# Will this change to a Trainium2 kernel pass its check?

The kernel runs 3 model parts in a row (vith, minicpm2, bitnet) on the 8 cores of one Trainium2 chip. It is written with Tile and Bass and kept as a source tree under src/, which a build step joins into one file. The check builds it, runs it in the instruction-level simulator with the race detector on, and compares the outputs with a reference. The source before the change passes.

## The change

~~~diff
--- a/src/common/norm.py
+++ b/src/common/norm.py
@@ -1,6 +1,6 @@
 from src.common.hw import ALU, BF16, CORES, F32, FN
 from src.common.section import wait
-BANK = 2
+BANK, STAT_BANK = 2, 7
 WIDE = 12 * 32
 _LIVES = (("v0", "start", "v_mlp"), ("v1", "start", "v_mlp"), ("ma", "v_mlp", "m_ab"), ("mb", "v_mlp", "b_mlp"), ("mc", "m_ab", "b_attn"), ("b", "m_c", "end"))
 ENTRIES = [
@@ -27,8 +27,8 @@
 def center(k, tag, x, x16, gain, x_at=0, x16_at=0):
     nc, tiles, n = k.nc, x.shape[1], x.shape[2]
     sq, xg = (flat(k.sb[f"nm_{kind}_{tag}"], tiles, n) for kind in ("sq", "xg"))
-    mean = k.bank(BANK, 128, n)
-    wait(nc.tensor, k.act, x16_at)
+    mean = k.bank(STAT_BANK, 128, n)
+    wait(nc.tensor, k.dve, x16_at)
     v = column_sums(k, mean, x16, range(tiles))
     wait(nc.vector, k.dve, x_at)
     wait(nc.vector, k.pe, v)
@@ -37,7 +37,7 @@
     v = k.act.mark(nc.scalar.activation(sq, xg, FN.Square))
     wait(nc.vector, k.act, v)
     k.dve.mark(nc.vector.tensor_tensor(xg, xg, along(gain, n), op=ALU.mult))
-    k.finish(pe=[BANK, "ones", *k.named(x16)], dve=[BANK, f"nm_xg_{tag}", *k.named(x, gain)], act=[f"nm_sq_{tag}", f"nm_xg_{tag}"])
+    k.finish(pe=[STAT_BANK, "ones", *k.named(x16)], dve=[STAT_BANK, f"nm_xg_{tag}", *k.named(x, gain)], act=[f"nm_sq_{tag}", f"nm_xg_{tag}"])
     yield
     return v
 def runs(tiles_of):
@@ -63,7 +63,7 @@
     nc, n, tiles = k.nc, out.shape[2], out.shape[1]
     have = max(tiles_of) + 1
     sq, xg = flat(k.sb[f"nm_sq_{tag}"], have, n), flat(k.sb[f"nm_xg_{tag}"], tiles, n)
-    row, ps = k.sb[f"nm_row_{tag}"][:, 0:n], k.bank(BANK, 128, n, col0=256)
+    row, ps = k.sb[f"nm_row_{tag}"][:, 0:n], k.bank(STAT_BANK, 128, n, col0=256)
     wait(nc.tensor, k.act, squared)
     v = column_sums(k, ps, sq, tiles_of)
     v = rstd(k, row, ps, 128 * len(tiles_of), v)
@@ -75,6 +75,6 @@
         v = k.dve.mark(nc.vector.tensor_tensor(xg, xg, spread(row, tiles), op=ALU.mult))
         wait(nc.vector, k.dve, v)
         k.dve.mark(nc.vector.tensor_tensor(out, xg, along(bias, n), op=ALU.add))
-    k.finish(pe=[BANK, "ones", f"nm_sq_{tag}"], act=[BANK, "eps", f"nm_row_{tag}"], dve=[f"nm_row_{tag}", f"nm_xg_{tag}", *k.named(out, *([bias] if bias is not None else []))])
+    k.finish(pe=[STAT_BANK, "ones", f"nm_sq_{tag}"], act=[STAT_BANK, "eps", f"nm_row_{tag}"], dve=[f"nm_row_{tag}", f"nm_xg_{tag}", *k.named(out, *([bias] if bias is not None else []))])
     yield
 
--- a/src/common/partial.py
+++ b/src/common/partial.py
@@ -1,6 +1,6 @@
 from src.common.matmul import pipeline
 from src.common.section import wait
-def project(k, part, out, tiles, lhs, rhs, steps, banks, reads):
+def project(k, part, out, tiles, lhs, rhs, steps, banks, reads, every=None):
     nc, w = k.nc, part.width
     view = out.rearrange("p r (t n) -> p r t n", n=w)
     each = min(4, 512 // part.count)
@@ -11,6 +11,6 @@
         wait(engine, k.pe, v)
         dst = view[:, :, cuts[g][0] : cuts[g][-1] + 1, :]
         return line, line.mark(copy(dst, ps.rearrange("p (t r n) -> p r t n", t=len(cuts[g]), n=w)))
-    yield from pipeline(k, groups, banks, take)
+    yield from pipeline(k, groups, banks, take, every)
     k.finish(pe=[*banks, *reads], dve=[*banks, *k.named(out)], act=[*banks, *k.named(out)])
 
--- a/src/common/residual.py
+++ b/src/common/residual.py
@@ -9,14 +9,11 @@
         mm = nc.tensor.matmul(ps, lhsT=k.sb["ident"][:], rhs=rs[:, r, :], start=r == 0, stop=r == CORES - 1)
     v = k.pe.mark(mm)
     wait(nc.vector, k.pe, v)
-    out = x if keep else copy16
-    v = k.dve.mark(nc.vector.scalar_tensor_tensor(out, ps.rearrange("p (t n) -> p t n", n=n), scale, x, op0=ALU.mult, op1=ALU.add))
-    k.finish(pe=[bank, "ident", *k.named(rs)], dve=[bank, *k.named(x, out)])
-    copied = 0
-    if keep and copy16 is not None:
-        wait(nc.scalar, k.dve, v)
-        copied = k.act.mark(nc.scalar.copy(copy16, x))
-        k.finish(act=k.named(x, copy16))
+    x_at = copy_at = 0
+    for out in ([copy16] if copy16 is not None else []) + ([x] if keep else []):
+        v = k.dve.mark(nc.vector.scalar_tensor_tensor(out, ps.rearrange("p (t n) -> p t n", n=n), scale, x, op0=ALU.mult, op1=ALU.add))
+        x_at, copy_at = (v, copy_at) if out is x else (x_at, v)
+    k.finish(pe=[bank, "ident", *k.named(rs)], dve=[bank, *k.named(x, *([copy16] if copy16 is not None else []))])
     yield
-    return v, copied
+    return x_at, copy_at
 
--- a/src/main.py
+++ b/src/main.py
@@ -14,7 +14,7 @@
     nc = tc.nc
     arena = Arena(nc, consts.ENTRIES + vectors.ENTRIES + norm.ENTRIES + vith.ENTRIES + minicpm2.ENTRIES + bitnet.ENTRIES, STAGES)
     k = Kernel(tc, ins, outs, arena)
-    k.dram = {"v_out": nc.dram_tensor("v_out", [512, 1280], BF16), "m_out": nc.dram_tensor("m_out", [512, 1536], BF16)}
+    k.dram = {"v_out": nc.dram_tensor("v_out", [512, 1280], BF16, addr_space="Shared"), "m_out": nc.dram_tensor("m_out", [512, 1536], BF16, addr_space="Shared")}
     receivers = [name for name in arena.sb if name.startswith(RECEIVERS)]
     with tc.manual_schedule(), exchange.opened(k, [*receivers, *k.dram.values()]):
         run(k, Stream(k, vith.LOADS + bitnet.KEYS + minicpm2.LOADS + bitnet.LOADS, STAGES))
--- a/src/minicpm2/mlp.py
+++ b/src/minicpm2/mlp.py
@@ -38,11 +38,11 @@
     k.dve.mark(k.nc.vector.memset(k.sb["m_wo2"][64:128, :], 0.0))
     k.finish(dve=["m_wdown", "m_wo2"])
     yield
-def down(k, part, lo=0, hi=TILES):
+def down(k, part, every=None):
     sb, n = k.sb, part.name
     yield from partial.project(
-        k, part, sb[f"m_part{n}"][:], range(lo, hi),
+        k, part, sb[f"m_part{n}"][:], range(TILES),
         lambda s, m: sb["m_wdown"][:, s, m * 128 : (m + 1) * 128], lambda s: sb[f"m_hid{n}"][:, s, :],
-        HID_TILES, BANKS, ["m_wdown", f"m_hid{n}"],
+        HID_TILES, BANKS, ["m_wdown", f"m_hid{n}"], every,
     )
 
--- a/src/schedule.py
+++ b/src/schedule.py
@@ -45,7 +45,7 @@
     weave(k, "v_down0", v_mlp.down(k, V0), (stream.beside(3), 0, 1))
     v_oproj.share(k, V0)
     weave(k, "v_up1", v_mlp.up(k, V1), (stream.beside(4), 0, 1))
-    weave(k, "v_down1", v_mlp.down(k, V1), (_v0_to_m(k), 0, 1), (stream.beside(2), 0, 1))
+    weave(k, "v_down1", v_mlp.down(k, V1, every=5), (_v0_to_m(k), 0, 1), (stream.beside(2), 0, 1))
     m_norms.share(k, A)
     m_norms.share(k, B)
     v_oproj.share(k, V1)
@@ -66,18 +66,19 @@
     m_norms.share(k, C)
     weave(k, "m_norm2a", m_norms.second(k, A), (m_norms.keep_input(k, C), 2, 1))
     m_norms.share(k, A)
-    weave(k, "m_qkvc", m_qkv.run(k, C), (stream.beside(6), 0, 1))
+    weave(k, "m_qkvc", m_qkv.run(k, C), (v_output.turn(k, V0, (6, 7)), 0, 1), (stream.beside(6), 0, 1))
+    v_output.store(k, V0)
     weave(k, "m_gatea", m_mlp.gate_up(k, A, every=12, lag=1), (m_attention.run(k, C, (0,)), 0, 1))
     weave(k, "m_downa", m_mlp.down(k, A), (m_attention.run(k, C, (1,)), 0, 1))
     m_oproj.share(k, A)
-    weave(k, "m_attnc2", m_attention.run(k, C, (2,)), (v_output.turn(k, V0, (0, 1)), 0, 1))
+    weave(k, "m_attnc2", m_attention.run(k, C, (2,)), (v_output.turn(k, V1, (0, 1)), 0, 1))
+    v_output.store(k, V1)
     k.stage = "m_c"
+    weave(k, "b_first", _a_to_bitnet(k))
+    b_norms.share(k)
     weave(k, "m_oprojc", m_oproj.run(k, C))
     m_oproj.share(k, C)
-    v_output.store(k, V0)
-    weave(k, "b_first", _a_to_bitnet(k))
-    b_norms.share(k)
-    weave(k, "m_attnb0", m_attention.run(k, B, (0, 1)), (v_output.turn(k, V1, (0, 1)), 1, 1), (m_output.turn(k, A, (0, 1)), 4, 1))
+    weave(k, "m_attnb0", m_attention.run(k, B, (0, 1)), (m_output.turn(k, A, (0, 1)), 3, 1))
 def _a_to_bitnet(k):
     yield from m_output.finish(k, A)
     yield from b_norms.first(k, k.dve.count)
@@ -87,7 +88,6 @@
     b_qkv.share(k)
     weave(k, "m_norm2c", m_norms.second(k, C), (b_norms.keep_input(k), 1, 1))
     m_norms.share(k, C)
-    v_output.store(k, V1)
     b_norms.slices(k)
     m_output.store(k, A)
     weave(k, "m_attnb2", m_attention.run(k, B, (2,)), (stream.beside(5), 0, 1))
--- a/src/vith/mlp.py
+++ b/src/vith/mlp.py
@@ -19,11 +19,11 @@
     yield from pipeline(k, groups, banks, take, lag=lag)
     nc.scalar.preload_act_table_set(LN_EXP)
     k.finish(pe=[*banks, "v_wup", f"v_hall{n}"], act=[*banks, "vec", f"v_hid{n}"])
-def down(k, part, lo=0, hi=TILES):
+def down(k, part, every=None):
     sb, n = k.sb, part.name
     yield from partial.project(
-        k, part, sb[f"v_part{n}"][:], range(lo, hi),
+        k, part, sb[f"v_part{n}"][:], range(TILES),
         lambda s, m: sb["v_wdown"][:, s, m * 128 : (m + 1) * 128], lambda s: sb[f"v_hid{n}"][:, s, :],
-        HID_TILES, BANKS, ["v_wdown", f"v_hid{n}"],
+        HID_TILES, BANKS, ["v_wdown", f"v_hid{n}"], every,
     )
 
~~~

## Review

The diff makes center wait on k.dve instead of k.act for x16_at, makes residual return DVE marks, and moves the statistics to bank 7. Which callers pass x16_at, and which code names banks, the residual function or project?

~~~text
$ grep -rnE 'center\(|residual|BANKS? ?=|BANK\b|k\.bank\(|\.finish\(k|statistics|project\(|bank=' src
src/minicpm2/output.py:1:from src.common import exchange, norm, residual, rows
src/minicpm2/output.py:7:    yield from residual.add(k, k.sb[f"m_x{n}"][:], k.sb[f"m_rs{n}"][:], norm.BANK, scale=DAMP, copy16=k.sb[f"m_y{n}"][:], keep=False)
src/minicpm2/mlp.py:6:BANKS = (0, 1)
src/minicpm2/mlp.py:43:    yield from partial.project(
src/minicpm2/attention.py:19:        ps = k.bank(bank, DIM, part.count, row0=row)
src/minicpm2/qkv.py:7:    ps = k.bank(bank, rows, part.count)
src/minicpm2/qkv.py:20:    ps = k.bank(bank, 128, n)
src/minicpm2/qkv.py:55:    ps = k.bank(1, 128, part.count)
src/minicpm2/norms.py:1:from src.common import exchange, norm, residual
src/minicpm2/norms.py:23:    x_at, _ = yield from residual.add(k, x, sb[f"m_rs{n}"][:], norm.BANK, scale=DAMP)
src/minicpm2/oproj.py:3:BANKS = (0, 1)
src/minicpm2/oproj.py:7:    yield from partial.project(
src/schedule.py:53:    yield from v_output.finish(k, V0)
src/schedule.py:57:    yield from v_output.finish(k, V1)
src/schedule.py:82:    yield from m_output.finish(k, A)
src/schedule.py:117:    weave(k, "m_gateb", m_mlp.gate_up(k, B, every=12), (m_output.finish(k, C), 1, 1))
src/schedule.py:125:    weave(k, "m_finb", m_output.finish(k, B))
src/common/norm.py:3:BANK = 2
src/common/norm.py:27:def center(k, tag, x, x16, gain, x_at=0, x16_at=0):
src/common/norm.py:30:    mean = k.bank(BANK, 128, n)
src/common/norm.py:40:    k.finish(pe=[BANK, "ones", *k.named(x16)], dve=[BANK, f"nm_xg_{tag}", *k.named(x, gain)], act=[f"nm_sq_{tag}", f"nm_xg_{tag}"])
src/common/norm.py:66:    row, ps = k.sb[f"nm_row_{tag}"][:, 0:n], k.bank(BANK, 128, n, col0=256)
src/common/norm.py:78:    k.finish(pe=[BANK, "ones", f"nm_sq_{tag}"], act=[BANK, "eps", f"nm_row_{tag}"], dve=[f"nm_row_{tag}", f"nm_xg_{tag}", *k.named(out, *([bias] if bias is not None else []))])
src/common/partial.py:3:def project(k, part, out, tiles, lhs, rhs, steps, banks, reads):
src/common/attention.py:3:S_BANKS, T_BANKS = (3, 4, 5), (6, 7)
src/common/attention.py:20:        scored[u] = k.pe.mark(unit.score(k.bank(S_BANKS[u % 3], unit.rows, unit.keys)))
src/common/attention.py:23:        ps = k.bank(S_BANKS[u % 3], unit.rows, unit.keys)
src/common/matmul.py:12:        ps = k.bank(bank, rows, cols * len(products))
src/common/matmul.py:28:            mm = k.nc.tensor.matmul(k.bank(bank, 128, 512), lhsT=k.sb["ident"][:], rhs=k.sb["filler"][:], start=True, stop=True)
src/common/residual.py:7:    ps = k.bank(bank, 128, size)
src/vith/output.py:1:from src.common import exchange, norm, residual, rows
src/vith/output.py:8:    yield from residual.add(k, k.sb[f"v_x{n}"][:], k.sb[f"v_rs{n}"][:], norm.BANK, copy16=k.sb[f"v_y{n}"][:], keep=False)
src/vith/mlp.py:7:BANKS = (0, 1)
src/vith/mlp.py:24:    yield from partial.project(
src/vith/attention.py:12:            ps = k.bank(bank, DIM, part.count)
src/vith/norms.py:1:from src.common import exchange, norm, residual
src/vith/norms.py:9:    squared = yield from norm.center(k, tag, x, x, k.sb["v_ga"][:])
src/vith/norms.py:20:    x_at, x16_at = yield from residual.add(k, x, sb[f"v_rs{n}"][:], norm.BANK, copy16=x16)
src/vith/norms.py:21:    squared = yield from norm.center(k, tag, x, x16, sb["vec"][:, column("vith_g_m")], x_at, x16_at)
src/vith/oproj.py:3:BANKS = (0, 1)
(75 lines in all)
~~~

The callers are in src/vith/norms.py: line 9 passes x as its own x16 without x16_at, and lines 20-21 take both marks from residual.add. Line 9 was waiting with zero; what do both calls look like?

~~~text
$ cat -n src/vith/norms.py | sed -n '1,50p'
1	from src.common import exchange, norm, residual
2	from src.common.hw import ALU
3	from src.common.vectors import column
4	from src.vith.config import TILES
5	def share(k, part):
6	    exchange.gather(k, k.sb[f"v_hall{part.name}"][:], k.sb[f"v_h{part.name}"][:].rearrange("p t n -> p (t n)"))
7	def first(k, part):
8	    x, tag = k.sb["v_xperm"][:, :, part.slots], f"v{part.name}"
9	    squared = yield from norm.center(k, tag, x, x, k.sb["v_ga"][:])
10	    yield from norm.scale(k, tag, k.sb[f"v_h{part.name}"][:], range(TILES), squared, bias=k.sb["v_ba"][:])
11	def add_bias(k, part, name):
12	    x = k.sb[f"v_x{part.name}"]
13	    bias = norm.along(k.sb["vec"][:, column(name)], part.width)
14	    k.dve.mark(k.nc.vector.tensor_tensor(x[:], x[:], bias, op=ALU.add))
15	    k.finish(dve=[f"v_x{part.name}", "vec"])
16	    yield
17	def second(k, part):
18	    n, sb, tag = part.name, k.sb, f"v{part.name}"
19	    x, x16 = sb[f"v_x{n}"][:], sb[f"v_x16{n}"][:]
20	    x_at, x16_at = yield from residual.add(k, x, sb[f"v_rs{n}"][:], norm.BANK, copy16=x16)
21	    squared = yield from norm.center(k, tag, x, x16, sb["vec"][:, column("vith_g_m")], x_at, x16_at)
22	    yield from norm.scale(k, tag, sb[f"v_h{n}"][:], range(TILES), squared, bias=sb["vec"][:, column("vith_b_m")])
23	    yield from add_bias(k, part, "vith_b_down")
~~~

The grep also showed that src/schedule.py calls the finish functions, and the diff moves weaves in that file. In which order do the norms, the attention and the turns of V0 and V1 stand, and what shares a weave with a user of bank 7?

~~~text
$ cat -n src/schedule.py | sed -n '26,105p'
26	    weave(k, "warm_start", warm(k, 3, 1, 8))
27	def _vith(k, stream):
28	    k.stage = "v_qkv"
29	    weave(k, "v_qkv0", v_qkv.run(k, V0), (stream.beside(6), 0, 1))
30	    weave(k, "v_qkv1", v_qkv.run(k, V1), (stream.beside(6), 0, 1))
31	    weave(k, "m_tables", m_tables.turn(k))
32	    weave(k, "b_tables", b_tables.build(k))
33	    k.stage = "v_attn"
34	    weave(k, "v_attn0", v_attention.run(k, V0), (stream.beside(6), 0, 1), (warm(k, 0, 6, 3), 0, 1))
35	    weave(k, "v_oproj0", v_oproj.run(k, V0))
36	    v_oproj.share(k, V0)
37	    weave(k, "v_attn1", v_attention.run(k, V1), (stream.beside(2), 0, 1), (warm(k, 0, 6, 3), 0, 1))
38	    weave(k, "v_norm0", v_norms.second(k, V0), (v_oproj.run(k, V1), 0, 1))
39	    v_norms.share(k, V0)
40	    v_oproj.share(k, V1)
41	    weave(k, "b_keys", b_cache.turns(k, [(lo, min(60, lo + 8), 3 + i % 5, i % 2 == 0) for i, lo in enumerate(range(0, 60, 8))]), (m_mlp.clear(k), 4, 1))
42	    k.stage = "v_mlp"
43	    weave(k, "v_up0", v_norms.second(k, V1), (v_mlp.up(k, V0, banks=(0, 1, 3, 4), lag=3), 0, 1), (stream.beside(6), 0, 1))
44	    v_norms.share(k, V1)
45	    weave(k, "v_down0", v_mlp.down(k, V0), (stream.beside(3), 0, 1))
46	    v_oproj.share(k, V0)
47	    weave(k, "v_up1", v_mlp.up(k, V1), (stream.beside(4), 0, 1))
48	    weave(k, "v_down1", v_mlp.down(k, V1), (_v0_to_m(k), 0, 1), (stream.beside(2), 0, 1))
49	    m_norms.share(k, A)
50	    m_norms.share(k, B)
51	    v_oproj.share(k, V1)
52	def _v0_to_m(k):
53	    yield from v_output.finish(k, V0)
54	    for part in (A, B):
55	        yield from m_norms.first(k, part, k.dve.count)
56	def _v1_to_m(k):
57	    yield from v_output.finish(k, V1)
58	    yield from m_norms.first(k, C, k.dve.count)
59	def _minicpm2(k, stream):
60	    k.stage = "m_ab"
61	    weave(k, "m_qkva", warm(k, 3, 1, 8), (m_qkv.run(k, A), 0, 1), (m_norms.keep_input(k, A), 0, 1))
62	    weave(k, "m_attna", m_attention.run(k, A), (m_qkv.run(k, B), 0, 1), (stream.beside(5), 0, 1))
63	    weave(k, "m_oproja", m_oproj.run(k, A))
64	    m_oproj.share(k, A)
65	    weave(k, "m_firstc", _v1_to_m(k), (stream.beside(2), 0, 1), (m_norms.keep_input(k, B), 3, 1))
66	    m_norms.share(k, C)
67	    weave(k, "m_norm2a", m_norms.second(k, A), (m_norms.keep_input(k, C), 2, 1))
68	    m_norms.share(k, A)
69	    weave(k, "m_qkvc", m_qkv.run(k, C), (stream.beside(6), 0, 1))
70	    weave(k, "m_gatea", m_mlp.gate_up(k, A, every=12, lag=1), (m_attention.run(k, C, (0,)), 0, 1))
71	    weave(k, "m_downa", m_mlp.down(k, A), (m_attention.run(k, C, (1,)), 0, 1))
72	    m_oproj.share(k, A)
73	    weave(k, "m_attnc2", m_attention.run(k, C, (2,)), (v_output.turn(k, V0, (0, 1)), 0, 1))
74	    k.stage = "m_c"
75	    weave(k, "m_oprojc", m_oproj.run(k, C))
76	    m_oproj.share(k, C)
77	    v_output.store(k, V0)
78	    weave(k, "b_first", _a_to_bitnet(k))
79	    b_norms.share(k)
80	    weave(k, "m_attnb0", m_attention.run(k, B, (0, 1)), (v_output.turn(k, V1, (0, 1)), 1, 1), (m_output.turn(k, A, (0, 1)), 4, 1))
81	def _a_to_bitnet(k):
82	    yield from m_output.finish(k, A)
83	    yield from b_norms.first(k, k.dve.count)
84	def _bitnet(k, stream):
85	    k.stage = "b_attn"
86	    weave(k, "b_qkv", b_qkv.run(k))
87	    b_qkv.share(k)
88	    weave(k, "m_norm2c", m_norms.second(k, C), (b_norms.keep_input(k), 1, 1))
89	    m_norms.share(k, C)
90	    v_output.store(k, V1)
91	    b_norms.slices(k)
92	    m_output.store(k, A)
93	    weave(k, "m_attnb2", m_attention.run(k, B, (2,)), (stream.beside(5), 0, 1))
94	    weave(k, "b_rope", b_rope.run(k), (warm(k, 3, 3, 2), 0, 1))
95	    weave(k, "b_scores", b_scores.run(k), (warm(k, 3, 3, 2), 0, 1))
96	    weave(k, "b_mix", b_mix.run(k))
97	    b_mix.share(k)
98	    k.stage = "b_oproj"
99	    weave(k, "m_gatec0", m_mlp.gate_up(k, C, 0, 2, every=12), (stream.beside(4), 0, 1))
100	    weave(k, "b_oproj", b_oproj.run(k))
101	    b_oproj.share(k)
102	    weave(k, "m_gatec1", m_mlp.gate_up(k, C, 2, 4, every=12), (stream.beside(4), 0, 1))
103	    k.stage = "b_mlp"
104	    weave(k, "b_norm2", b_norms.second(k), (m_oproj.run(k, B), 0, 1))
105	    b_norms.share(k)
~~~

In src/vith/norms.py, lines 8-9 pass v_xperm as both x and x16 with marks of zero. In src/schedule.py, line 43 runs second(V1) beside v_mlp.up; line 69 gains a turn on banks 6 and 7. What do center, scale and the first lines of src/common/norm.py place and wait for?

~~~text
$ cat -n src/common/norm.py | sed -n '1,80p'
1	from src.common.hw import ALU, BF16, CORES, F32, FN
2	from src.common.section import wait
3	BANK = 2
4	WIDE = 12 * 32
5	_LIVES = (("v0", "start", "v_mlp"), ("v1", "start", "v_mlp"), ("ma", "v_mlp", "m_ab"), ("mb", "v_mlp", "b_mlp"), ("mc", "m_ab", "b_attn"), ("b", "m_c", "end"))
6	ENTRIES = [
7	    (f"nm_{kind}_{name}", (128, size), dtype, first, last)
8	    for name, first, last in _LIVES
9	    for kind, size, dtype in (("sq", WIDE, BF16), ("xg", WIDE, F32), ("row", 64, F32))
10	]
11	def spread(ap, tiles):
12	    return ap.unsqueeze(1).broadcast_to([ap.shape[0], tiles, ap.shape[1]])
13	def along(ap, n):
14	    return ap.unsqueeze(2).broadcast_to([ap.shape[0], ap.shape[1], n])
15	def flat(buffer, tiles, n):
16	    return buffer[:, 0 : tiles * n].rearrange("p (t n) -> p t n", n=n)
17	def column_sums(k, ps, src, tiles):
18	    for i, t in enumerate(tiles):
19	        mm = k.nc.tensor.matmul(ps, lhsT=k.sb["ones"][:], rhs=src[:, t, :], start=i == 0, stop=i == len(tiles) - 1)
20	    return k.pe.mark(mm)
21	def rstd(k, row, ps, width, after):
22	    act = k.nc.scalar
23	    wait(act, k.pe, after)
24	    v = k.act.mark(act.activation(row, ps, FN.Ln, bias=k.sb["eps"][:], scale=1.0 / width))
25	    wait(act, k.act, v)
26	    return k.act.mark(act.activation(row, row, FN.Exp, scale=-0.5))
27	def center(k, tag, x, x16, gain, x_at=0, x16_at=0):
28	    nc, tiles, n = k.nc, x.shape[1], x.shape[2]
29	    sq, xg = (flat(k.sb[f"nm_{kind}_{tag}"], tiles, n) for kind in ("sq", "xg"))
30	    mean = k.bank(BANK, 128, n)
31	    wait(nc.tensor, k.act, x16_at)
32	    v = column_sums(k, mean, x16, range(tiles))
33	    wait(nc.vector, k.dve, x_at)
34	    wait(nc.vector, k.pe, v)
35	    v = k.dve.mark(nc.vector.scalar_tensor_tensor(xg, spread(mean, tiles), -1.0 / (128 * tiles), x, op0=ALU.mult, op1=ALU.add))
36	    wait(nc.scalar, k.dve, v)
37	    v = k.act.mark(nc.scalar.activation(sq, xg, FN.Square))
38	    wait(nc.vector, k.act, v)
39	    k.dve.mark(nc.vector.tensor_tensor(xg, xg, along(gain, n), op=ALU.mult))
40	    k.finish(pe=[BANK, "ones", *k.named(x16)], dve=[BANK, f"nm_xg_{tag}", *k.named(x, gain)], act=[f"nm_sq_{tag}", f"nm_xg_{tag}"])
41	    yield
42	    return v
43	def runs(tiles_of):
44	    out, first = [], 0
45	    for i in range(1, len(tiles_of) + 1):
46	        if i == len(tiles_of) or tiles_of[i] != tiles_of[i - 1] + 1:
47	            out.append((first, i, tiles_of[first]))
48	            first = i
49	    return out
50	def squares(k, tag, x, gain, tiles_of, x_at=0):
51	    nc, n = k.nc, x.shape[2]
52	    sq = flat(k.sb[f"nm_sq_{tag}"], x.shape[1], n)
53	    xg = flat(k.sb[f"nm_xg_{tag}"], len(tiles_of), n)
54	    wait(nc.scalar, k.dve, x_at)
55	    wait(nc.vector, k.dve, x_at)
56	    squared = k.act.mark(nc.scalar.activation(sq, x, FN.Square))
57	    for first, last, at in runs(tiles_of):
58	        v = k.dve.mark(nc.vector.tensor_tensor(xg[:, first:last, :], x[:, at : at + last - first, :], along(gain[:, first:last], n), op=ALU.mult))
59	    k.finish(act=[f"nm_sq_{tag}", *k.named(x)], dve=[f"nm_xg_{tag}", *k.named(x, gain)])
60	    yield
61	    return squared
62	def scale(k, tag, out, tiles_of, squared, bias=None):
63	    nc, n, tiles = k.nc, out.shape[2], out.shape[1]
64	    have = max(tiles_of) + 1
65	    sq, xg = flat(k.sb[f"nm_sq_{tag}"], have, n), flat(k.sb[f"nm_xg_{tag}"], tiles, n)
66	    row, ps = k.sb[f"nm_row_{tag}"][:, 0:n], k.bank(BANK, 128, n, col0=256)
67	    wait(nc.tensor, k.act, squared)
68	    v = column_sums(k, ps, sq, tiles_of)
69	    v = rstd(k, row, ps, 128 * len(tiles_of), v)
70	    wait(nc.vector, k.act, v)
71	    wait(nc.vector, k.dve, k.dve.count)
72	    if bias is None:
73	        k.dve.mark(nc.vector.tensor_tensor(out, xg, spread(row, tiles), op=ALU.mult))
74	    else:
75	        v = k.dve.mark(nc.vector.tensor_tensor(xg, xg, spread(row, tiles), op=ALU.mult))
76	        wait(nc.vector, k.dve, v)
77	        k.dve.mark(nc.vector.tensor_tensor(out, xg, along(bias, n), op=ALU.add))
78	    k.finish(pe=[BANK, "ones", f"nm_sq_{tag}"], act=[BANK, "eps", f"nm_row_{tag}"], dve=[f"nm_row_{tag}", f"nm_xg_{tag}", *k.named(out, *([bias] if bias is not None else []))])
79	    yield
~~~

The statistics now go to STAT_BANK 7 while residual.add keeps norm.BANK, which is bank 2, by the diff. Which writes and reads does src/common/residual.py order by marks, and what does the old split between the vector and scalar engines look like?

~~~text
$ cat -n src/common/residual.py | sed -n '1,30p'
1	from src.common.hw import ALU, CORES
2	from src.common.section import wait
3	def add(k, x, rs, bank, scale=1.0, copy16=None, keep=True):
4	    nc, tiles, n = k.nc, x.shape[1], x.shape[2]
5	    size = tiles * n
6	    assert size <= 512, "one bank"
7	    ps = k.bank(bank, 128, size)
8	    for r in range(CORES):
9	        mm = nc.tensor.matmul(ps, lhsT=k.sb["ident"][:], rhs=rs[:, r, :], start=r == 0, stop=r == CORES - 1)
10	    v = k.pe.mark(mm)
11	    wait(nc.vector, k.pe, v)
12	    out = x if keep else copy16
13	    v = k.dve.mark(nc.vector.scalar_tensor_tensor(out, ps.rearrange("p (t n) -> p t n", n=n), scale, x, op0=ALU.mult, op1=ALU.add))
14	    k.finish(pe=[bank, "ident", *k.named(rs)], dve=[bank, *k.named(x, out)])
15	    copied = 0
16	    if keep and copy16 is not None:
17	        wait(nc.scalar, k.dve, v)
18	        copied = k.act.mark(nc.scalar.copy(copy16, x))
19	        k.finish(act=k.named(x, copy16))
20	    yield
21	    return v, copied
~~~

The diff moves calls of v_output.turn and v_output.store and adds every. Which lines name v_out and every, and which stage names exist?

~~~text
$ grep -rnE '"v_(y|x|rs|x16|hall|h|part)[^"]*"|f"v_(y|x|rs|x16|out|t)|v_out|m_out|STAGES ?=|"nm_|"m_(y|x|rs)|every' src
src/main.py:10:RECEIVERS = ("v_hall", "v_rs", "m_hall", "m_rs", "b_hall", "b_mine", "b_xs", "b_hidall", "b_outall", "m_rowsall")
src/main.py:17:    k.dram = {"v_out": nc.dram_tensor("v_out", [512, 1280], BF16), "m_out": nc.dram_tensor("m_out", [512, 1536], BF16)}
src/minicpm2/output.py:7:    yield from residual.add(k, k.sb[f"m_x{n}"][:], k.sb[f"m_rs{n}"][:], norm.BANK, scale=DAMP, copy16=k.sb[f"m_y{n}"][:], keep=False)
src/minicpm2/output.py:9:    yield from rows.turn(k, _rows(k, part), k.sb[f"m_y{part.name}"][:], banks)
src/minicpm2/output.py:11:    exchange.rows_everywhere(k, k.dram["m_out"][:, :], _rows(k, part), (part,))
src/minicpm2/output.py:14:    k.nc.sync.dma_start(k.outs[1][rows, :], k.dram["m_out"][rows, :])
src/minicpm2/mlp.py:7:def gate_up(k, part, lo=0, hi=HID_TILES, every=None, lag=0):
src/minicpm2/mlp.py:34:    yield from pipeline(k, groups, BANKS, take, every, lag)
src/minicpm2/plan.py:47:        (f"m_x{_n}", (128, TILES, _w), F32, "m_ab", _out),
src/minicpm2/plan.py:54:        (f"m_rs{_n}", (128, CORES, TILES * _w), BF16, {"a": "v_mlp", "b": "b_attn", "c": "m_ab"}[_n], _out),
src/minicpm2/plan.py:56:        (f"m_y{_n}", (128, TILES, _w), BF16, _out, "end"),
src/minicpm2/norms.py:7:    return k.sb[f"v_y{half.name}"][:, :, slots]
src/minicpm2/norms.py:15:    x, y = k.sb[f"m_x{part.name}"], _input(k, part)
src/minicpm2/norms.py:22:    x = sb[f"m_x{n}"][:]
src/minicpm2/norms.py:23:    x_at, _ = yield from residual.add(k, x, sb[f"m_rs{n}"][:], norm.BANK, scale=DAMP)
src/minicpm2/oproj.py:13:    exchange.swap(k, k.sb[f"m_rs{part.name}"][:], k.sb[f"m_part{part.name}"][:])
src/schedule.py:6:from src.minicpm2 import attention as m_attention, mlp as m_mlp, norms as m_norms, oproj as m_oproj, output as m_output, qkv as m_qkv, tables as m_tables
src/schedule.py:7:from src.vith import attention as v_attention, embed, mlp as v_mlp, norms as v_norms, oproj as v_oproj, output as v_output, qkv as v_qkv
src/schedule.py:8:STAGES = ["start", "v_qkv", "v_attn", "v_mlp", "m_ab", "m_c", "b_attn", "b_oproj", "b_mlp", "tail", "end"]
src/schedule.py:53:    yield from v_output.finish(k, V0)
src/schedule.py:57:    yield from v_output.finish(k, V1)
src/schedule.py:70:    weave(k, "m_gatea", m_mlp.gate_up(k, A, every=12, lag=1), (m_attention.run(k, C, (0,)), 0, 1))
src/schedule.py:73:    weave(k, "m_attnc2", m_attention.run(k, C, (2,)), (v_output.turn(k, V0, (0, 1)), 0, 1))
src/schedule.py:77:    v_output.store(k, V0)
src/schedule.py:80:    weave(k, "m_attnb0", m_attention.run(k, B, (0, 1)), (v_output.turn(k, V1, (0, 1)), 1, 1), (m_output.turn(k, A, (0, 1)), 4, 1))
src/schedule.py:82:    yield from m_output.finish(k, A)
src/schedule.py:90:    v_output.store(k, V1)
src/schedule.py:92:    m_output.store(k, A)
src/schedule.py:99:    weave(k, "m_gatec0", m_mlp.gate_up(k, C, 0, 2, every=12), (stream.beside(4), 0, 1))
src/schedule.py:102:    weave(k, "m_gatec1", m_mlp.gate_up(k, C, 2, 4, every=12), (stream.beside(4), 0, 1))
src/schedule.py:114:    v_output.to_dram(k)
src/schedule.py:115:    m_output.to_dram(k, A)
src/schedule.py:117:    weave(k, "m_gateb", m_mlp.gate_up(k, B, every=12), (m_output.finish(k, C), 1, 1))
src/schedule.py:118:    weave(k, "m_rowsc", m_output.turn(k, C, (6, 7)))
src/schedule.py:119:    m_output.store(k, C)
src/schedule.py:124:    m_output.to_dram(k, C)
src/schedule.py:125:    weave(k, "m_finb", m_output.finish(k, B))
src/schedule.py:126:    weave(k, "m_rowsb", m_output.turn(k, B, (6, 7)))
src/schedule.py:127:    m_output.store_last(k, B)
src/common/norm.py:7:    (f"nm_{kind}_{name}", (128, size), dtype, first, last)
(99 lines in all)
~~~

residual.add waits on the scalar engine only for the old copy, and in their own lines norm.scale waits on squared alone before writing its bank and norm.center reads x16 after one wait. The diff passes every=5 into pipeline. Which bank and tile does every touch in src/common/matmul.py, and does it write one that norm.scale also writes?

~~~text
$ cat -n src/common/matmul.py | sed -n '1,60p'
1	from src.common.section import wait
2	def pipeline(k, groups, banks, take, every=None, lag=0):
3	    assert lag < len(banks)
4	    pe, free, filled, issued = k.nc.tensor, {}, [], 0
5	    def evacuate():
6	        g, ps, count = filled.pop(0)
7	        free[banks[g % len(banks)]] = take(g, ps, count)
8	    for g, (rows, cols, products) in enumerate(groups):
9	        bank = banks[g % len(banks)]
10	        if bank in free:
11	            wait(pe, *free[bank])
12	        ps = k.bank(bank, rows, cols * len(products))
13	        for i, steps in enumerate(products):
14	            for s, (lhsT, rhs) in enumerate(steps):
15	                mm = pe.matmul(ps[:, i * cols : (i + 1) * cols], lhsT=lhsT, rhs=rhs, start=s == 0, stop=s == len(steps) - 1)
16	                issued += 1
17	                if every and issued % every == 0 and (s < len(steps) - 1 or i < len(products) - 1):
18	                    yield
19	        filled.append((g, ps, k.pe.mark(mm)))
20	        if len(filled) > lag:
21	            evacuate()
22	        yield
23	    while filled:
24	        evacuate()
25	def warm(k, bank, steps, count):
26	    for step in range(steps):
27	        for _ in range(count):
28	            mm = k.nc.tensor.matmul(k.bank(bank, 128, 512), lhsT=k.sb["ident"][:], rhs=k.sb["filler"][:], start=True, stop=True)
29	        k.pe.mark(mm)
30	        if step == steps - 1:
31	            k.finish(pe=[bank, "ident", "filler"])
32	        yield
~~~

In src/common/matmul.py every is a yield inside a group, at line 18, and touches no bank of its own. Lines 10-11 guard reuse only inside the pipeline. Where are wait, mark, rows_everywhere and weave defined, so that reuse between sections can be followed?

~~~text
$ grep -rnE 'def (finish|named|bank|wait|mark|weave|rows_everywhere|opened|turn|share|store|store_last|to_dram|gather|swap|keep_input|run|add|__init__|begin)\b|class |addr_space|"v_x16|f"v_x16|f"v_y|f"v_rowsT?|DRAM|collective|keep_input' src
src/minicpm2/output.py:5:def finish(k, part):
src/minicpm2/output.py:8:def turn(k, part, banks):
src/minicpm2/output.py:10:def store(k, part):
src/minicpm2/output.py:12:def to_dram(k, *parts):
src/minicpm2/output.py:15:def store_last(k, part):
src/minicpm2/tables.py:17:def turn(k):
src/minicpm2/attention.py:27:def run(k, part, heads=range(HEADS)):
src/minicpm2/qkv.py:37:def run(k, part):
src/minicpm2/norms.py:7:    return k.sb[f"v_y{half.name}"][:, :, slots]
src/minicpm2/norms.py:8:def share(k, part):
src/minicpm2/norms.py:14:def keep_input(k, part):
src/minicpm2/oproj.py:4:def run(k, part):
src/minicpm2/oproj.py:12:def share(k, part):
src/schedule.py:61:    weave(k, "m_qkva", warm(k, 3, 1, 8), (m_qkv.run(k, A), 0, 1), (m_norms.keep_input(k, A), 0, 1))
src/schedule.py:65:    weave(k, "m_firstc", _v1_to_m(k), (stream.beside(2), 0, 1), (m_norms.keep_input(k, B), 3, 1))
src/schedule.py:67:    weave(k, "m_norm2a", m_norms.second(k, A), (m_norms.keep_input(k, C), 2, 1))
src/schedule.py:88:    weave(k, "m_norm2c", m_norms.second(k, C), (b_norms.keep_input(k), 1, 1))
src/schedule.py:128:def run(k, stream):
src/common/parts.py:2:class Part:
src/common/parts.py:3:    def __init__(self, name, slot, width, first):
src/common/section.py:3:class Line:
src/common/section.py:4:    def __init__(self, tc, name):
src/common/section.py:6:    def mark(self, inst):
src/common/section.py:10:def wait(engine, line, count):
src/common/section.py:13:class Lines:
src/common/section.py:14:    def __init__(self, tc):
src/common/section.py:33:def weave(k, name, main, *others):
src/common/arena.py:35:class Arena:
src/common/arena.py:36:    def __init__(self, nc, entries, stages):
src/common/stream.py:3:class Load:
src/common/stream.py:4:    def __init__(self, name, src, stage, view=lambda t: t[:], cut=1):
src/common/stream.py:15:class Stream:
src/common/stream.py:16:    def __init__(self, k, loads, stages):
src/common/rows.py:2:def turn(k, out, y, banks):
src/common/vectors.py:29:def turn(k, bank):
src/common/attention.py:7:class Unit:
src/common/attention.py:8:    def __init__(self, rows, keys, score, starts, store):
src/common/attention.py:10:def run(k, units, p_ring, stat, mixes, by_act):
src/common/attention.py:31:    def turn(u):
src/common/attention.py:44:    def store(u):
(83 lines in all)
~~~

The grep printed section.py as the home of Line, wait and weave; it printed no definition of rows_everywhere within the lines shown. How do wait, mark and weave in src/common/section.py order one weave after another and one task beside another?

~~~text
$ cat -n src/common/section.py | sed -n '1,75p'
1	from contextlib import contextmanager
2	SETS = 3
3	class Line:
4	    def __init__(self, tc, name):
5	        self.sem, self.count = tc.alloc_semaphore(name), 0
6	    def mark(self, inst):
7	        inst.then_inc(self.sem, 1)
8	        self.count += 1
9	        return self.count
10	def wait(engine, line, count):
11	    if count:
12	        engine.wait_ge(line.sem, count)
13	class Lines:
14	    def __init__(self, tc):
15	        self.sets = [{n: Line(tc, f"{n}{i}") for n in ("pe", "act", "dve", "pool")} for i in range(SETS)]
16	        self.turn = 0
17	    def next(self):
18	        self.turn += 1
19	        lines = self.sets[self.turn % SETS]
20	        for line in lines.values():
21	            line.count = 0
22	        return lines
23	@contextmanager
24	def section(k, name):
25	    lines = k.lines.next()
26	    k.pe, k.act, k.dve, k.pool = (lines[n] for n in ("pe", "act", "dve", "pool"))
27	    k.done = {}
28	    with k.tc.tile_critical(name=name, done=k.done):
29	        yield
30	        for line in lines.values():
31	            if line.count:
32	                k.done.setdefault((line.sem, line.count), [])
33	def weave(k, name, main, *others):
34	    with section(k, name):
35	        for i, _ in enumerate(main):
36	            for stage, first, every in others:
37	                if i >= first and (i - first) % every == 0:
38	                    next(stage, None)
39	        for stage, _, _ in others:
40	            for _ in stage:
41	                pass
~~~

section.py lines 17-25 show counts restarting per section, lines 33-41 the tasks of one weave sharing it; line 28 hands the done entries to tile_critical. The hazards are bank 7 or 6 shared inside one weave, a V1 row tile used before its stage, queue order and Shared memory. Which banks and row tiles do the tasks name?

~~~text
$ grep -rnE '[vm]_rows[^e]|"m_c"|v_norms\.first|embed\.[a-z_]+\(k|vectors\.turn|finish\(pe=\[(\*?banks?\b|[0-9*]|bank)|for .*bank.* in |, [0-9], [0-9]\)\)|bank = ' src
src/main.py:10:RECEIVERS = ("v_hall", "v_rs", "m_hall", "m_rs", "b_hall", "b_mine", "b_xs", "b_hidall", "b_outall", "m_rowsall")
src/minicpm2/output.py:4:    return k.sb[{"a": "m_rowsa", "b": "rows0", "c": "rows1"}[part.name]][0 : part.width, :]
src/minicpm2/output.py:16:    exchange.gather(k, k.sb["m_rowsall"][:], _rows(k, part))
src/minicpm2/output.py:17:    k.nc.sync.dma_start(k.outs[1][part.cols, :].rearrange("(r n) f -> n r f", n=part.width), k.sb["m_rowsall"][:])
src/minicpm2/tables.py:30:    k.finish(pe=[0, 1, "m_trig", "ident"], dve=["m_trig", "m_p"], act=[0, 1, "m_cos", "m_sin"])
src/minicpm2/mlp.py:35:    k.finish(pe=[*BANKS, "m_wgate", "m_wup", f"m_hall{n}"], act=[*BANKS, "m_gate"], dve=[*BANKS, "m_gate", f"m_hid{n}"])
src/minicpm2/plan.py:11:    ("m_wqkv", (128, TILES, PARTS), BF16, "v_qkv", "m_c"),
src/minicpm2/plan.py:17:    ("m_turn", (128, 128), BF16, "start", "m_c"),
src/minicpm2/plan.py:18:    ("m_scale", (128, 2), F32, "start", "m_c"),
src/minicpm2/plan.py:20:    ("m_cos", (128, TOKENS), BF16, "start", "m_c"),
src/minicpm2/plan.py:21:    ("m_sin", (128, TOKENS), BF16, "start", "m_c"),
src/minicpm2/plan.py:22:    ("m_raw", (128, 2, 256), BF16, "m_ab", "m_c"),
src/minicpm2/plan.py:23:    ("m_t1", (128, 2, 256), F32, "m_ab", "m_c"),
src/minicpm2/plan.py:24:    ("m_t2", (128, 2, 256), F32, "m_ab", "m_c"),
src/minicpm2/plan.py:25:    ("m_vt", (DIM, TOKENS), BF16, "m_ab", "m_c"),
src/minicpm2/plan.py:32:    ("m_rowsall", (20, CORES, WIDTH), BF16, "tail", "end"),
src/minicpm2/plan.py:33:    ("m_rowsa", (12, WIDTH), BF16, "m_c", "end"),
src/minicpm2/plan.py:39:    "a": (("m_ab", "m_ab"), "m_ab", ("m_ab", "m_ab"), "m_c"),
src/minicpm2/plan.py:40:    "b": (("m_c", "b_attn"), "b_mlp", ("tail", "tail"), "tail"),
src/minicpm2/plan.py:41:    "c": (("m_ab", "m_ab"), "m_c", ("b_oproj", "b_mlp"), "tail"),
src/schedule.py:8:STAGES = ["start", "v_qkv", "v_attn", "v_mlp", "m_ab", "m_c", "b_attn", "b_oproj", "b_mlp", "tail", "end"]
src/schedule.py:10:    embed.load(k)
src/schedule.py:11:    embed.load_vectors(k)
src/schedule.py:16:    weave(k, "embed", embed.turn(k))
src/schedule.py:18:        weave(k, f"v_first{half.name}", v_norms.first(k, half))
src/schedule.py:23:    weave(k, "vectors", vectors.turn(k, 3))
src/schedule.py:26:    weave(k, "warm_start", warm(k, 3, 1, 8))
src/schedule.py:29:    weave(k, "v_qkv0", v_qkv.run(k, V0), (stream.beside(6), 0, 1))
src/schedule.py:30:    weave(k, "v_qkv1", v_qkv.run(k, V1), (stream.beside(6), 0, 1))
src/schedule.py:34:    weave(k, "v_attn0", v_attention.run(k, V0), (stream.beside(6), 0, 1), (warm(k, 0, 6, 3), 0, 1))
src/schedule.py:37:    weave(k, "v_attn1", v_attention.run(k, V1), (stream.beside(2), 0, 1), (warm(k, 0, 6, 3), 0, 1))
src/schedule.py:38:    weave(k, "v_norm0", v_norms.second(k, V0), (v_oproj.run(k, V1), 0, 1))
src/schedule.py:41:    weave(k, "b_keys", b_cache.turns(k, [(lo, min(60, lo + 8), 3 + i % 5, i % 2 == 0) for i, lo in enumerate(range(0, 60, 8))]), (m_mlp.clear(k), 4, 1))
src/schedule.py:43:    weave(k, "v_up0", v_norms.second(k, V1), (v_mlp.up(k, V0, banks=(0, 1, 3, 4), lag=3), 0, 1), (stream.beside(6), 0, 1))
src/schedule.py:45:    weave(k, "v_down0", v_mlp.down(k, V0), (stream.beside(3), 0, 1))
src/schedule.py:47:    weave(k, "v_up1", v_mlp.up(k, V1), (stream.beside(4), 0, 1))
src/schedule.py:48:    weave(k, "v_down1", v_mlp.down(k, V1), (_v0_to_m(k), 0, 1), (stream.beside(2), 0, 1))
src/schedule.py:61:    weave(k, "m_qkva", warm(k, 3, 1, 8), (m_qkv.run(k, A), 0, 1), (m_norms.keep_input(k, A), 0, 1))
src/schedule.py:62:    weave(k, "m_attna", m_attention.run(k, A), (m_qkv.run(k, B), 0, 1), (stream.beside(5), 0, 1))
src/schedule.py:65:    weave(k, "m_firstc", _v1_to_m(k), (stream.beside(2), 0, 1), (m_norms.keep_input(k, B), 3, 1))
(80 lines in all)
~~~

The lines show rows0 and rows1 for parts b and c in src/minicpm2/output.py, but not their stages or the V tiles; v_norms.first runs in its own weave. Which stages hold rows0 and rows1, and which banks does m_qkv name beside banks 6 and 7?

~~~text
$ grep -rnE 'rows[01]|"rows|rows\{|def rows_everywhere|rows_everywhere\(|m_wqkv|"m_turn"|"m_vt"|"m_raw"|k\.bank\(bank|v_y|v_x16|(_project|_rotate|_values|_turn|_rope|_heads?|project|rotate)\(k?|6, 7|pe=\[[0-9b*]' src
src/minicpm2/output.py:4:    return k.sb[{"a": "m_rowsa", "b": "rows0", "c": "rows1"}[part.name]][0 : part.width, :]
src/minicpm2/output.py:11:    exchange.rows_everywhere(k, k.dram["m_out"][:, :], _rows(k, part), (part,))
src/minicpm2/tables.py:9:    g, m = k.nc.gpsimd, k.sb["m_turn"]
src/minicpm2/tables.py:30:    k.finish(pe=[0, 1, "m_trig", "ident"], dve=["m_trig", "m_p"], act=[0, 1, "m_cos", "m_sin"])
src/minicpm2/mlp.py:35:    k.finish(pe=[*BANKS, "m_wgate", "m_wup", f"m_hall{n}"], act=[*BANKS, "m_gate"], dve=[*BANKS, "m_gate", f"m_hid{n}"])
src/minicpm2/mlp.py:43:    yield from partial.project(
src/minicpm2/plan.py:11:    ("m_wqkv", (128, TILES, PARTS), BF16, "v_qkv", "m_c"),
src/minicpm2/plan.py:17:    ("m_turn", (128, 128), BF16, "start", "m_c"),
src/minicpm2/plan.py:22:    ("m_raw", (128, 2, 256), BF16, "m_ab", "m_c"),
src/minicpm2/plan.py:25:    ("m_vt", (DIM, TOKENS), BF16, "m_ab", "m_c"),
src/minicpm2/plan.py:34:    ("rows0", (32, WIDTH), BF16, "m_ab", "end"),
src/minicpm2/plan.py:35:    ("rows1", (32, WIDTH), BF16, "m_ab", "end"),
src/minicpm2/plan.py:63:    Load("m_wqkv", _tiles("minicpm2_w_q", cols=slice(0, 128)), "v_qkv", _part(0, 128)),
src/minicpm2/plan.py:64:    Load("m_wqkv", _tiles("minicpm2_w_k"), "v_qkv", _part(128, 192)),
src/minicpm2/plan.py:65:    Load("m_wqkv", _tiles("minicpm2_w_q", cols=slice(128, 192)), "v_qkv", _part(192, 256)),
src/minicpm2/plan.py:66:    Load("m_wqkv", _tiles("minicpm2_w_v"), "v_qkv", _part(256, 320)),
src/minicpm2/attention.py:19:        ps = k.bank(bank, DIM, part.count, row0=row)
src/minicpm2/attention.py:41:        pe=[*banks, *names, *(["m_q01"] if set(heads) - {2} else []), *(["m_kq"] if set(heads) - {1} else []), *(["m_k2"] if set(heads) - {0} else []), "m_v", "ident", "causal"],
src/minicpm2/qkv.py:7:    ps = k.bank(bank, rows, part.count)
src/minicpm2/qkv.py:9:        mm = k.nc.tensor.matmul(ps, lhsT=k.sb["m_wqkv"][:, t, lo : lo + rows], rhs=h[:, :, t, :], start=t == 0, stop=t == TILES - 1)
src/minicpm2/qkv.py:14:    raw = k.act.mark(nc.scalar.copy(sb["m_raw"][:, i, 0:n], ps))
src/minicpm2/qkv.py:20:    ps = k.bank(bank, 128, n)
src/minicpm2/qkv.py:22:    v = k.pe.mark(nc.tensor.matmul(ps, lhsT=sb["m_turn"][:], rhs=sb["m_raw"][:, i, 0:n], start=True, stop=True))
src/minicpm2/qkv.py:27:def _turn_values(k, part, bank, copied):
src/minicpm2/qkv.py:34:        tr = nc.tensor.transpose(ps[:, i * DIM : (i + 1) * DIM], sb["m_vt"][:, TILE_STARTS[c] : TILE_STARTS[c] + rows], sb["ident"][0:DIM, 0:DIM])
src/minicpm2/qkv.py:50:    copied = k.act.mark(nc.scalar.copy(sb["m_vt"][:, part.cols], psv))
src/minicpm2/qkv.py:61:    _turn_values(k, part, 0, copied)
src/minicpm2/qkv.py:63:        pe=[0, 1, f"m_hall{part.name}", "m_wqkv", "m_turn", "m_raw", "m_kq", "m_vt", "swap", "ident"],
src/minicpm2/qkv.py:64:        act=[0, 1, "m_raw", "m_vt", "m_k2"],
src/minicpm2/norms.py:7:    return k.sb[f"v_y{half.name}"][:, :, slots]
src/minicpm2/oproj.py:7:    yield from partial.project(
src/schedule.py:118:    weave(k, "m_rowsc", m_output.turn(k, C, (6, 7)))
src/schedule.py:126:    weave(k, "m_rowsb", m_output.turn(k, B, (6, 7)))
src/common/partial.py:3:def project(k, part, out, tiles, lhs, rhs, steps, banks, reads):
src/common/partial.py:15:    k.finish(pe=[*banks, *reads], dve=[*banks, *k.named(out)], act=[*banks, *k.named(out)])
src/common/vectors.py:34:    k.finish(pe=[bank, "vec_rows", "ident"], dve=[bank, "vec"])
src/common/attention.py:3:S_BANKS, T_BANKS = (3, 4, 5), (6, 7)
src/common/matmul.py:12:        ps = k.bank(bank, rows, cols * len(products))
src/common/matmul.py:28:            mm = k.nc.tensor.matmul(k.bank(bank, 128, 512), lhsT=k.sb["ident"][:], rhs=k.sb["filler"][:], start=True, stop=True)
src/common/matmul.py:31:            k.finish(pe=[bank, "ident", "filler"])
(63 lines in all)
~~~

Rows0 and rows1 live from m_ab to end (src/minicpm2/plan.py lines 34-35), so the earlier stage is covered if V uses them; m_qkv's finish lists banks 0 and 1 for PE. Open is addr_space Shared and the unwaited same-engine overwrite of x: what does the library say about both?

~~~text
$ grep -rnE '["'"'"']Shared["'"'"']|[Ss]hared (DRAM|dram|HBM|tensor|scratch)|write[- ]after[- ]read|\bWAR\b' lib/concourse
(library or docs, not printed)
~~~

The output of the library grep is not printed, and both points stay open. The exchange code, the bitnet banks and the later weaves stay unread.

## Verdict

1. Residual: the old scalar copy of x into x16 followed the DVE mark, and center waited on k.act (norm.py:31). The change writes copy16 first and x second, both on DVE, so the first reads the old x; center waits on the DVE mark of each in the same section (section.py:23-27), and finish names both. Values stay the same. The same-engine overwrite of x without a wait was not settled in the library: likely harmless.
2. Bank 7: the V weaves run beside v_oproj (0, 1) or v_mlp.up (0, 1, 3, 4), schedule.py:38 and 43; v_first has its own weave (line 18). Attention names 6 and 7 (attention.py:3) in other weaves of the lines read. For A and B in v_down1, the wait on squared (norm.py:67) follows the earlier Ln on ACT. Bitnet's banks and the late weaves are open.
3. V0's turn on 6 and 7 runs beside m_qkv, whose finish names 0 and 1 (qkv.py:63-64). rows0 and rows1 live from m_ab (plan.py:34-35); that V uses them is likely, not read.
4. every only yields inside a group (matmul.py:17-18); the pipeline's own marks keep their order.
5. Shared v_out and m_out: exchange was not read. Support for Shared is likely. A pair race stays open and is the risk that weighs most. It is likely ordered by the collective, hence a pass.

Forecast: passes.

## The check

~~~text
tile_stack_vith_minicpm2_bitnet.py: 50 modules, 1653 lines
Relative error of output 0 in the simulator: 3.357e-03
Relative error of output 1 in the simulator: 3.805e-03
Relative error of output 2 in the simulator: 6.495e-03
1 passed
~~~

## What the pass rests on

The changed kernel passed, with errors of 3.357e-03, 3.805e-03 and 6.495e-03. The DVE wait on x16 in norm.center now carries the order that ACT carried before. In v_norm0 the first step of the V1 projection stands between residual.add and center; how many matmuls and waits does src/vith/oproj.py put there on PE?

~~~text
$ cat -n src/vith/oproj.py | sed -n '1,25p'
1	from src.common import exchange, partial
2	from src.vith.config import HEADS, TILES
3	BANKS = (0, 1)
4	def run(k, part):
5	    sb, n = k.sb, part.name
6	    yield from partial.project(
7	        k, part, sb[f"v_part{n}"][:], range(TILES),
8	        lambda s, m: sb["v_wo"][:, s, m * 128 : (m + 1) * 128], lambda s: sb[f"v_mix{n}"][:, s, :],
9	        HEADS, BANKS, ["v_wo", f"v_mix{n}"],
10	    )
11	def share(k, part):
12	    exchange.swap(k, k.sb[f"v_rs{part.name}"][:], k.sb[f"v_part{part.name}"][:])
~~~

oproj.py lines 6-10 give project HEADS steps over TILES on banks 0 and 1, and pipeline waits only when a bank is reused, so the first group has no DVE wait in its own lines. How many heads are there, and where is v_x16 declared?

~~~text
$ grep -rnE 'HEADS|TILES ?=|x16|V0|V1|v_x' src/vith
src/vith/config.py:3:TILES = WIDTH // 128
src/vith/config.py:4:HEADS = 2
src/vith/config.py:6:MINE = HEADS * DIM
src/vith/config.py:8:HID_TILES = HIDDEN // 128
src/vith/output.py:2:from src.common.parts import A, B, C, V0
src/vith/output.py:8:    yield from residual.add(k, k.sb[f"v_x{n}"][:], k.sb[f"v_rs{n}"][:], norm.BANK, copy16=k.sb[f"v_y{n}"][:], keep=False)
src/vith/output.py:12:    exchange.rows_everywhere(k, k.dram["v_out"][:, :], _rows(k, part), (A, B) if part is V0 else (C,))
src/vith/plan.py:2:from src.common.parts import HALVES, V0
src/vith/plan.py:4:from src.vith.config import DIM, HEADS, HIDDEN, HID_TILES, MINE, TILES, WIDTH
src/vith/plan.py:15:    ("v_wo", (DIM, HEADS, WIDTH), BF16, "start", "v_attn"),
src/vith/plan.py:20:    ("v_xtok", (OWN, WIDTH), BF16, "start", "start"),
src/vith/plan.py:21:    ("v_xperm", (128, TILES, OWN), BF16, "start", "start"),
src/vith/plan.py:22:    ("v_q", (DIM, HEADS, TOKENS), BF16, "v_qkv", "v_attn"),
src/vith/plan.py:23:    ("v_k", (DIM, HEADS, TOKENS), BF16, "v_qkv", "v_attn"),
src/vith/plan.py:24:    ("v_vt", (DIM, HEADS, TOKENS), BF16, "v_qkv", "v_qkv"),
src/vith/plan.py:32:        (f"v_x{_n}", (128, TILES, _w), F32, "start", "m_ab"),
src/vith/plan.py:34:        (f"v_x16{_n}", (128, TILES, _w), BF16, "v_attn", "v_mlp"),
src/vith/plan.py:36:        (f"v_pt{_n}", (128, HEADS, 4, _p.count), BF16, "v_attn", "v_attn"),
src/vith/plan.py:37:        (f"v_mix{_n}", (DIM, HEADS, _p.count), BF16, "v_attn", "v_attn"),
src/vith/plan.py:38:        (f"v_part{_n}", (128, CORES, TILES * _w), BF16, "v_attn", "v_mlp" if _p is V0 else "m_ab"),
src/vith/plan.py:39:        (f"v_rs{_n}", (128, CORES, TILES * _w), BF16, "start", "v_mlp" if _p is V0 else "m_ab"),
src/vith/plan.py:41:        (f"v_y{_n}", (128, TILES, _w), BF16, "v_mlp", "m_ab" if _p is V0 else "m_c"),
src/vith/attention.py:4:from src.vith.config import DIM, HEADS
src/vith/attention.py:20:        for j in range(HEADS)
src/vith/embed.py:9:        k.nc.sync.dma_start(k.sb["v_xtok"][part.slots, :], k.ins["vith_x"][bass.ds(pid * part.width + part.first, part.width), :])
src/vith/embed.py:21:    nc, xt = k.nc, k.sb["v_xtok"]
src/vith/embed.py:24:    k.finish(pe=[0, "v_xtok", "ident"])
src/vith/embed.py:26:    k.dve.mark(nc.vector.tensor_copy(k.sb["v_xperm"][:], first))
src/vith/embed.py:27:    k.finish(dve=[0, "v_xperm"])
src/vith/embed.py:30:    k.finish(pe=[1, "v_xtok", "ident"])
src/vith/embed.py:33:        k.act.mark(nc.scalar.copy(k.sb[f"v_x{half.name}"][:], second[:, :, half.slots]))
src/vith/embed.py:34:    k.finish(act=[1, "v_x0", "v_x1"])
src/vith/qkv.py:5:from src.vith.config import DIM, HEADS, SCALE, TILES
src/vith/qkv.py:10:    jobs = [(w, column(b).start + j, out, j) for w, b, out in ORDER for j in range(HEADS)]
src/vith/qkv.py:22:    turned = k.bank16(2, 128, 2 * HEADS * DIM)
src/vith/qkv.py:25:        for j in range(HEADS):
src/vith/qkv.py:26:            at = (c * HEADS + j) * DIM
src/vith/norms.py:8:    x, tag = k.sb["v_xperm"][:, :, part.slots], f"v{part.name}"
src/vith/norms.py:12:    x = k.sb[f"v_x{part.name}"]
src/vith/norms.py:15:    k.finish(dve=[f"v_x{part.name}", "vec"])
(45 lines in all)
~~~

src/vith/config.py line 4 gives two heads, and src/vith/plan.py line 34 places v_x16 from v_attn, after x was filled elsewhere. The DVE wait is the line of norm.center that orders PE's read of x16 after its DVE write. Does the check fail once that line is gone, and with which kind of message?

In norm.center, wait(nc.tensor, k.dve, x16_at) holds PE's column sums until the DVE write of x16 in residual.add is done; it replaces the old wait on the scalar copy. Both lie in one section, where marks and waits order engines. PE's earlier work in v_norm0, the residual matmuls and the first V1 projection group, has no wait on that DVE write in its own lines. Without the line the column sums and the write have no order, so the race detector should report a data race on v_x160, or the read check bytes not yet written.

~~~diff
--- a/src/common/norm.py
+++ b/src/common/norm.py
@@ -28,7 +28,6 @@
     nc, tiles, n = k.nc, x.shape[1], x.shape[2]
     sq, xg = (flat(k.sb[f"nm_{kind}_{tag}"], tiles, n) for kind in ("sq", "xg"))
     mean = k.bank(STAT_BANK, 128, n)
-    wait(nc.tensor, k.dve, x16_at)
     v = column_sums(k, mean, x16, range(tiles))
     wait(nc.vector, k.dve, x_at)
     wait(nc.vector, k.pe, v)
~~~

The check should fail, most likely as a data race (RaceCondition) between the DVE write of v_x16 and PE's column sums; if PE reads before the write lands, a bad read of v_x16 instead.

~~~text
tile_stack_vith_minicpm2_bitnet.py: 50 modules, 1652 lines
E   concourse.bass_interp.WorkerRaceCondition: Worker process crashed during simulation: 1 (exit code 1), 2 (exit code 1), 3 (exit code 1), 4 (exit code 1), 6 (exit code 1), 7 (exit code 1), 8 (exit code 1)
E   Worker 1 raised bass_rust.RaceCondition: Single-core race (core 0)
E   READ(timed_kernel/v_x160_140) without proper synchronization with prior op WRITE(timed_kernel/v_x160_140) which is DVE instruction #62, but this READ is only synchronized with DVE instructions through #61.
E   Prior Instruction I-1036 : DVE TensorScalarPtr wait:S[pe1]>=26 out=[dt.bfloat16@timed_kernel/v_x160_140_set:[[320, 128], [1, 320]]] in=[dt.float32@bank2_set:[[512, 128], [1, 320]], 1, dt.float32@timed_kernel/v_x0_138_set:[[320, 128], [1, 320]]] op0=AluOpType.mult reverse0=False op1=AluOpType.add reverse1=False apply_transpose=False is_tensor_scalar_addr=False is_scalar_tensor_tensor=True is_tensor_tensor_scan=False negate_second_output=False  update:S[dve1]++1 layer=timed_kernel
E   Current Instruction I-1044 :  PE Matmult wait:S[pe0]>=25 out=[dt.float32@bank7_set:[[512, 128], [1, 32]]] in=[dt.bfloat16@timed_kernel/v_x160_140_set:[[320, 128], [1, 32]], dt.bfloat16@timed_kernel/ones_97_set:[[128, 128], [1, 128]]] start_tensor_calc=True stop_tensor_calc=False tile_size=(128, 128) tile_position=(0, 0)  layer=timed_kernel
E   Prior WRITE AP: PhysicalAccessPattern(ap=[[320, 128], [1, 320]], offset=0, dtype=dt.bfloat16, dynamic_ap_info=None, memref='timed_kernel/v_x160_140', memsetref='timed_kernel/v_x160_140_set', shape_register=None, bass_ap=None)
E   Current READ AP: PhysicalAccessPattern(ap=[[320, 128], [1, 32]], offset=0, dtype=dt.bfloat16, dynamic_ap_info=None, memref='timed_kernel/v_x160_140', memsetref='timed_kernel/v_x160_140_set', shape_register=None, bass_ap=None)
E   Shadow view of prior WRITE:478
E   Shadow view of current READ:479
E   Prior Instruction Traceback:
E     File "test_sim_stack_vith_minicpm2_bitnet.py", line 1161, in test_tile_stack_vith_minicpm2_bitnet
E       _rtest()
E     File "test_sim_stack_vith_minicpm2_bitnet.py", line 867, in test_tile_stack_vith_minicpm2_bitnet
E       _ret = tile_stack_vith_minicpm2_bitnet_kernel(tc, ins, outs)
E     File "src/main.py:20, in tile_stack_vith_minicpm2_bitnet_kernel
E       schedule__run(k, common_stream__Stream(k, vith_plan__LOADS + bitnet_plan__KEYS + minicpm2_plan__LOADS + bitnet_plan__LOADS, schedule__STAGES))
E     File "src/schedule.py:131, in schedule__run
E       schedule___vith(k, stream)
E     File "src/schedule.py:38, in schedule___vith
E       common_section__weave(k, "v_norm0", vith_norms__second(k, common_parts__V0), (vith_oproj__run(k, common_parts__V1), 0, 1))
E     File "src/common/section.py:35, in common_section__weave
E       for i, _ in enumerate(main):
E     File "src/vith/norms.py:20, in vith_norms__second
E       x_at, x16_at = yield from common_residual__add(k, x, sb[f"v_rs{n}"][:], common_norm__BANK, copy16=x16)
E     File "src/common/residual.py:14, in common_residual__add
E       v = k.dve.mark(nc.vector.scalar_tensor_tensor(out, ps.rearrange("p (t n) -> p t n", n=n), scale, x, op0=common_hw__ALU.mult, op1=common_hw__ALU.add))
E   Current Instruction Traceback:
E     File "test_sim_stack_vith_minicpm2_bitnet.py", line 1161, in test_tile_stack_vith_minicpm2_bitnet
E       _rtest()
E     File "test_sim_stack_vith_minicpm2_bitnet.py", line 867, in test_tile_stack_vith_minicpm2_bitnet
E       _ret = tile_stack_vith_minicpm2_bitnet_kernel(tc, ins, outs)
E     File "src/main.py:20, in tile_stack_vith_minicpm2_bitnet_kernel
E       schedule__run(k, common_stream__Stream(k, vith_plan__LOADS + bitnet_plan__KEYS + minicpm2_plan__LOADS + bitnet_plan__LOADS, schedule__STAGES))
E     File "src/schedule.py:131, in schedule__run
E       schedule___vith(k, stream)
E     File "src/schedule.py:38, in schedule___vith
E       common_section__weave(k, "v_norm0", vith_norms__second(k, common_parts__V0), (vith_oproj__run(k, common_parts__V1), 0, 1))
E     File "src/common/section.py:35, in common_section__weave
E       for i, _ in enumerate(main):
E     File "src/vith/norms.py:21, in vith_norms__second
...
E     File "src/common/norm.py:19, in common_norm__column_sums
E       mm = k.nc.tensor.matmul(ps, lhsT=k.sb["ones"][:], rhs=src[:, t, :], start=i == 0, stop=i == len(tiles) - 1)
E   caused by RuntimeError: in instruction I-1044: OpDebugInfo(OpDebugInfoData { op_name: None, tensorizer_id: None, filename: Some("tile_stack_vith_minicpm2_bitnet.py"), lineno: Some(467), bass_funcname: Some("common_norm__column_sums"), kernel_name: Some("test_tile_stack_vith_minicpm2_bitnet:timed_kernel"), 
E   (The other workers' errors are in this exception's `raised`, and on stderr.)
1 failed
~~~

## Why

In residual.add (src/common/residual.py), the change moves the write of v_x16 from the scalar engine to DVE, and norm.center (src/common/norm.py) now has PE wait on the DVE mark x16_at instead of an ACT mark. The changed kernel passed. With only that wait removed, the check failed in v_norm0 with a RaceCondition: PE's matmul into bank 7 read v_x160 synchronized through DVE instruction #61, while its write was #62. The runs do not isolate bank 7, the Shared outputs, the moved turns and stores, every, or the unwaited overwrite of x on DVE.

In second of src/vith/norms.py, the column sums held where PE waited on the mark of the engine that wrote v_x16, ACT before the change and DVE after it, and raced where that wait was removed.

Read before the verdict: src/vith/norms.py:1-50, src/schedule.py:26-105, src/common/norm.py:1-80, src/common/residual.py:1-30, src/common/matmul.py:1-60, src/common/section.py:1-75.
